# Will this change to a Trainium2 kernel pass its check?

The kernel runs 3 model parts in a row (tinystar, lstm, stablelm) on the 8 cores of one Trainium2 chip. It is written with Tile and Bass and kept as a source tree under src/, which a build step joins into one file. The check builds it, runs it in the instruction-level simulator with the race detector on, and compares the outputs with a reference. The source before the change passes.

## The change

~~~diff
--- a/src/common/stream.py
+++ b/src/common/stream.py
@@ -15,7 +15,7 @@
         self.core, self.items, self.next, self.slot, self.count = core, list(items), 0, 0, 0
         self.landed = [core.tc.alloc_semaphore(f"landed{i}") for i in range(SEMAPHORES)]
         self.tiles, self.marks, self.gate, self.sections = {}, {}, None, []
-    def open(self, name, marks):
+    def open(self, name, marks=(None, None)):
         self.marks[name], self.marks[name + "+"] = marks
     def start(self, name):
         while name not in self.tiles:
@@ -33,7 +33,7 @@
         item, core = self.items[self.next], self.core
         self.next += 1
         if isinstance(item, Gate):
-            self.gate = self.marks[item.name]
+            self.gate = self.marks[item.name] or self.gate
             return
         if item.spot is None:
             spot, at = "ring", self.slot % SLOTS * SLOT
--- a/src/late.py
+++ b/src/late.py
@@ -1,8 +1,8 @@
 from src.stablelm.layer import Attention
 from src.tinystar import handover
 LATE = """
-    d0 r0 d1 k2  r1 p0 d2 k1  s r2 d3 k1 b1 b1  r3 b3 b1 b1 k2 b1 o d4 p2 r4 k4 d5 p3 r5 k3 b1  b1 p4 b1 b1
-    b1 d6 m6 y b2 p5  d7 r7 p6 v c b1 p7
+    d0 r0 k2 d1  r1 p0 d2 k1  s r2 d3 k2 b1 k2 b1  r3 b3 b1 b1 d4 b1 o k2 p2 r4 k2 d5 b1  b1 p3 b1 b1
+    r5 d6 p4 b1 m6 y d7 b2 p5  r7 p6 v c b1 p7
 """
 def late_layers(core, lstm, keys, angles, y0, outs):
     attention = kept = last = None
--- a/src/loads.py
+++ b/src/loads.py
@@ -12,17 +12,14 @@
     kv1, q1, o1, up1, down1 = tinystar.loads(ins, 1)
     return [
         kv0, q0,
-        Gate("kv0"), o0, *up0, *down0,
-        Gate("h0"), kv1, q1, o1,
-        Gate("sums0"), up1[0],
-        Gate("kv1"), up1[1], *down1, w_in, w_back, keys[0],
-        Gate("h1"), *keys[1:4],
-        Gate("xt"), lstm_o, *keys[4:6], sq,
-        Gate("state0"), sk,
-        Gate("state1"), keys[6],
-        Gate("state2"), sv, *keys[7:9],
-        Gate("state3"), *keys[9:12],
-        Gate("state4"), *keys[12:], *values[0:2],
-        Gate("state5"), so, *values[2:],
+        Gate("kv0"), o0, *up0, *down0, *keys[0:2],
+        Gate("h0"), kv1, q1, *keys[2:4],
+        Gate("sums0"), o1, keys[4],
+        Gate("kv1"), *up1, *down1, w_in,
+        Gate("h1"), w_back, keys[5],
+        Gate("sums1"), lstm_o,
+        Gate("xt"), *keys[6:8], sq, sk, sv, *keys[8:], *values[0:2], so,
+        Gate("qkv"), *values[2:8],
+        Gate("scores0"), *values[8:],
     ]
 
--- a/src/lstm/layer.py
+++ b/src/lstm/layer.py
@@ -33,8 +33,6 @@
         self.gates[t].recur(self.states[t], self.w_back)
         self.cell, mine = self.gates[t].close(self.cell, self.gate_bias)
         self.states[t + 1] = following.share(mine)
-        if t > 4:
-            self.core.stream.run_ahead(20)
     def project(self, t):
         part, place = self.input.part_of(t)
         if place == 0:
--- a/src/schedule.py
+++ b/src/schedule.py
@@ -41,6 +41,7 @@
                 first.append(lstm_weights.turn_gate_biases(core, "up"))
             elif norm == "a1":
                 core.stable_gains.turn("total")
+                keys.turn_groups(1, "SS")
             elif norm == "m1":
                 keys.turn_groups(1, "SS")
         x, lstm_input = tinystar.run(core, x, load_rest, idle)
@@ -48,7 +49,8 @@
         lstm_input.send_first(y0)
         keys.role = "late"
         core.nc.scalar.preload_act_table(ACT.Exp)
-        keys.turn_groups(2)
+        core.stream.run_ahead(30)
+        keys.turn_groups(3)
         core.warm(6, "rows")
         late_layers(core, Lstm(core, *first, late[1], lstm_input), keys, late[2], y0, outs)
 
--- a/src/stablelm/layer.py
+++ b/src/stablelm/layer.py
@@ -35,6 +35,8 @@
         project.rotated(core, bank[:, i, :], angles, qk[:, i, :, :], name)
     value = arena.bank("odd", [P, MINE], F32, name="sv_bank")
     project.project(core, h, "v", value[:])
+    core.stream.open("qkv")
+    core.stream.run_ahead(20)
     yield
     project.turned_queries(core, qk[:, 0, :, :], queries)
     yield
--- a/src/stablelm/scores.py
+++ b/src/stablelm/scores.py
@@ -34,6 +34,8 @@
     out = core.arena.tile("scores", [P, SEQS, 4], F32, name="scores")
     for half in range(SEQS // HALF):
         score_half(core, keys, queries, out, half)
+        core.stream.open(f"scores{half}")
+        core.stream.run_ahead(20)
         yield
     return out
 
--- a/src/tinystar/attend.py
+++ b/src/tinystar/attend.py
@@ -105,6 +105,8 @@
                     self.spread_tops(after)
                 self.weights(after, first)
             self.gather_values(b, j)
+            if n > max(TOPS):
+                self.core.warm(1, "wide", turn=n)
             if j == 0 and n:
                 self.turn(blocks[n - 1][0])
             if j == 2 * b + 1:
--- a/src/tinystar/output.py
+++ b/src/tinystar/output.py
@@ -4,7 +4,7 @@
 HALVES = columns(WIDTH, WIDTH // 2)
 def attention_output(core, i, x, mix):
     w, nc = core.stream.get(f"o{i}"), core.nc
-    core.warm(6, "total")
+    core.warm(4, "total")
     for turn, (lo, hi) in enumerate(HALVES):
         bank = core.arena.bank("queries", [P, WIDTH // 2], F32, turn=turn, name=f"o{i}_bank{turn}")
         pairs = [(mix[:, k, :], w[:, k, lo:hi]) for k in range(PAIRS)]
~~~

## Review

The change edits the weight stream's gate handling, the load order, the late schedule and several run-ahead points. This first look opens src/common/stream.py to find how a gate, a slot and a landed semaphore are set and what a missing mark would do.

~~~text
$ cat -n src/common/stream.py | sed -n '1,80p'
1	from src.common.order import wait_for
2	from src.common.ring import SLOT, SLOTS
3	from src.common.types import BF16
4	SEMAPHORES = 12
5	IN_FLIGHT = 4
6	RUN = 4608
7	class Load:
8	    def __init__(self, name, shape, parts, spot=None, at=0, run=RUN):
9	        self.name, self.shape, self.parts, self.spot, self.at, self.run = name, shape, parts, spot, at, run
10	class Gate:
11	    def __init__(self, name):
12	        self.name = name
13	class Stream:
14	    def __init__(self, core, items):
15	        self.core, self.items, self.next, self.slot, self.count = core, list(items), 0, 0, 0
16	        self.landed = [core.tc.alloc_semaphore(f"landed{i}") for i in range(SEMAPHORES)]
17	        self.tiles, self.marks, self.gate, self.sections = {}, {}, None, []
18	    def open(self, name, marks):
19	        self.marks[name], self.marks[name + "+"] = marks
20	    def start(self, name):
21	        while name not in self.tiles:
22	            self._step()
23	    def run_ahead(self, count):
24	        for _ in range(count):
25	            if self.next == len(self.items) or (isinstance(self.items[self.next], Gate) and self.items[self.next].name not in self.marks):
26	                return
27	            self._step()
28	    def get(self, name, ahead=4):
29	        self.start(name)
30	        self.run_ahead(ahead)
31	        return self.tiles[name]
32	    def _step(self):
33	        item, core = self.items[self.next], self.core
34	        self.next += 1
35	        if isinstance(item, Gate):
36	            self.gate = self.marks[item.name]
37	            return
38	        if item.spot is None:
39	            spot, at = "ring", self.slot % SLOTS * SLOT
40	            self.slot += 1
41	        else:
42	            spot, at = item.spot, item.at
43	        tile = core.arena.tile(spot, item.shape, BF16, at=at, name=f"w_{item.name}")
44	        landed = self.landed[self.count % SEMAPHORES]
45	        self.count += 1
46	        done = {(landed, 16 * len(item.parts)): [tile[:]]}
47	        with core.tc.tile_critical(name=f"load_{item.name}", done=done) as section:
48	            for pick, source in item.parts:
49	                core.nc.sync.dma_start(out=pick(tile), in_=source, max_dma_last_dim=item.run).then_inc(landed, 16)
50	        if self.gate is not None:
51	            wait_for(core.tc, section, self.gate.ins.name, "bulk loads wait for the exchange")
52	        self.sections.append(section)
53	        if len(self.sections) > IN_FLIGHT:
54	            wait_for(core.tc, section, self.sections[-1 - IN_FLIGHT].name, "an exchange queues behind loads in flight")
55	        self.tiles[item.name] = tile
56	def whole(tile):
57	    return tile[:]
~~~

Lines 18 to 37 show that a gate with no mark stops run_ahead but raises a key error under start; with the change, an empty mark keeps the earlier gate. This grep asks where every Load is built, with which spot and offset, and where stream calls open, start, get and run_ahead stand.

~~~text
$ grep -rnE 'Load\(|stream\.(open|start|get|run_ahead)|\.open\(|run_ahead|Gate\(|SLOTS?\b' src
src/tinystar/handover.py:29:        self.core.stream.open("xt", self.send(0, self.exchange, 0))
src/tinystar/output.py:6:    w, nc = core.stream.get(f"o{i}"), core.nc
src/tinystar/layer.py:44:            core.stream.start("up00")
src/tinystar/project.py:21:    w = core.stream.get(f"kv{i}")
src/tinystar/project.py:29:    core.stream.open(f"kv{i}", exchange.send(mine[:], "R (j m) f -> S (R m) j f", sizes={"m": 16}))
src/tinystar/project.py:32:    w = core.stream.get(f"q{i}")
src/tinystar/weights.py:9:    kv = Load(f"kv{i}", [P, KT, 2 * HEAD], [
src/tinystar/weights.py:13:    q = Load(f"q{i}", [P, KT, WIDTH], [(whole, spread(w["q"]))])
src/tinystar/weights.py:14:    o = Load(f"o{i}", [P, KT, WIDTH], [(whole, w["o"].rearrange("(k p) n -> p k n", p=P))])
src/tinystar/weights.py:18:        ups.append(Load(f"up{i}{j}", [P, KT, WIDTH], [(whole, spread(w["up"][:, cut]))]))
src/tinystar/weights.py:19:        downs.append(Load(f"down{i}{j}", [P, KT, WIDTH], [(whole, spread(w["down"][cut, :]))]))
src/tinystar/ffn.py:34:    core.stream.open(f"h{i}", exchange.send(h[:], 0))
src/tinystar/ffn.py:36:    ups = [core.stream.get(f"up{i}{j}", ahead=0) for j in range(CHUNKS)]
src/tinystar/ffn.py:37:    downs = [core.stream.get(f"down{i}{j}", ahead=0) for j in range(CHUNKS)]
src/tinystar/ffn.py:38:    core.stream.run_ahead(4)
src/tinystar/ffn.py:45:    core.stream.open(f"sums{i}", exchange.send(partial[:], 1))
src/tinystar/ffn.py:47:    core.stream.run_ahead(4)
src/schedule.py:22:        core.stream.start("q0")
src/common/stream.py:2:from src.common.ring import SLOT, SLOTS
src/common/stream.py:23:    def run_ahead(self, count):
src/common/stream.py:30:        self.run_ahead(ahead)
src/common/stream.py:39:            spot, at = "ring", self.slot % SLOTS * SLOT
src/common/plan.py:1:from src.common.ring import SLOT, SLOTS
src/common/plan.py:27:KEYS = lay(RING, [("ring", SLOT * (SLOTS + 1))])
src/common/plan.py:29:lay(RING + SLOT * SLOTS, tinystar.IN_RING, KEYS)
src/common/ring.py:1:SLOT = 9216
src/common/ring.py:2:SLOTS = 7
src/lstm/step.py:46:        self.core.stream.open(f"state{self.t}", self.exchange.send(mine[:], "R p f -> S p R f", part=self.part))
src/lstm/output.py:28:    core.stream.open("rows", exchange.send(flat, "R (c j) f -> S (j c) R f", sizes={"c": 8}))
src/lstm/layer.py:12:        self.w_in, self.w_back, self.w_o = stream.get("w_in"), stream.get("w_back"), stream.get("lstm_o")
src/lstm/layer.py:25:            self.core.stream.open(f"state{t}", self.input.send(ahead, following.exchange, 1))
src/lstm/layer.py:37:            self.core.stream.run_ahead(20)
src/lstm/weights.py:12:        Load("w_in", [P, KT, 4, P], gate_blocks(ins["lstm_w_in"], pid), "ring", WEIGHTS["w_in"]),
src/lstm/weights.py:13:        Load("w_back", [P, KT, 4, P], gate_blocks(ins["lstm_w_back"], pid), "ring", WEIGHTS["w_back"]),
src/lstm/weights.py:14:        Load("lstm_o", [P, KT, P], [(whole, ins["lstm_w_o"][:, :].rearrange("(k p) n -> p k n", p=P))], "ring", WEIGHTS["lstm_o"]),
src/loads.py:15:        Gate("kv0"), o0, *up0, *down0,
src/loads.py:16:        Gate("h0"), kv1, q1, o1,
src/loads.py:17:        Gate("sums0"), up1[0],
src/loads.py:18:        Gate("kv1"), up1[1], *down1, w_in, w_back, keys[0],
src/loads.py:19:        Gate("h1"), *keys[1:4],
(55 lines in all)
~~~

src/lstm/weights.py lines 12 to 14 put w_in, w_back and lstm_o at fixed ring offsets, while src/common/ring.py gives SLOT 9216 and SLOTS 7. How does src/common/plan.py lay the ring, the keys, the values and the late tensors?

~~~text
$ cat -n src/common/plan.py | sed -n '1,80p'
1	from src.common.ring import SLOT, SLOTS
2	from src.lstm import plan as lstm
3	from src.stablelm import plan as stablelm
4	from src.tinystar import plan as tinystar
5	SBUF_BYTES = 192 * 1024
6	BANK_BYTES = 2048
7	SPOTS = {}
8	BANKS = tinystar.BANKS | lstm.BANKS | stablelm.BANKS
9	def lay(first, table, limit=SBUF_BYTES):
10	    for name, size in table:
11	        assert name not in SPOTS and first % 32 == 0, name
12	        SPOTS[name] = (first, size)
13	        first += size
14	    assert first <= limit, f"{table[-1][0]} ends at {first}, {first - limit} bytes too far"
15	    return first
16	RING = lay(0, [
17	    ("fixed", 32),
18	    ("consts", 2688),
19	    ("gains", 384),
20	    ("stable_gains", 128),
21	    ("angles", 32),
22	    ("rows_late", 2560),
23	    ("small", 1024),
24	    *lstm.FIXED,
25	    *stablelm.FIXED,
26	])
27	KEYS = lay(RING, [("ring", SLOT * (SLOTS + 1))])
28	WORK = lay(KEYS, [("keys", 65536)])
29	lay(RING + SLOT * SLOTS, tinystar.IN_RING, KEYS)
30	lay(WORK, tinystar.WORK)
31	lay(WORK, lstm.WORK + stablelm.WORK)
32	GAP = RING + stablelm.GAP
33	lay(GAP, stablelm.EARLY, GAP + stablelm.GAP_BYTES)
34	lay(GAP, stablelm.LATE, GAP + stablelm.GAP_BYTES)
35	for table in (tinystar.SHARED, stablelm.SHARED):
36	    for spot, owner in table.items():
37	        SPOTS[spot] = SPOTS[owner]
~~~

This look asks how src/late.py turns the letters of the LATE string into steps, since the change reorders them.

~~~text
$ cat -n src/late.py | sed -n '1,60p'
1	from src.stablelm.layer import Attention
2	from src.tinystar import handover
3	LATE = """
4	    d0 r0 d1 k2  r1 p0 d2 k1  s r2 d3 k1 b1 b1  r3 b3 b1 b1 k2 b1 o d4 p2 r4 k4 d5 p3 r5 k3 b1  b1 p4 b1 b1
5	    b1 d6 m6 y b2 p5  d7 r7 p6 v c b1 p7
6	"""
7	def late_layers(core, lstm, keys, angles, y0, outs):
8	    attention = kept = last = None
9	    for piece in LATE.split():
10	        kind, _, value = piece[0], None, piece[1:]
11	        if kind == "d":
12	            lstm.drive(int(value))
13	        elif kind == "r":
14	            lstm.step(int(value))
15	        elif kind == "m":
16	            everywhere, firsts = attention.open_outs()
17	            firsts = [lstm.open_rows(2, 5), lstm.open_rows(5, 8), *firsts]
18	            attention.exchange = last = lstm.step_with_last_exchange(int(value), everywhere, firsts)
19	        elif kind == "p":
20	            lstm.project(int(value))
21	        elif kind == "s":
22	            lstm.share()
23	            attention = Attention(core, keys, angles, lstm.early)
24	        elif kind == "k":
25	            keys.turn_groups(int(value), "SS" if attention else "VS")
26	        elif kind == "b":
27	            attention.emit(int(value))
28	        elif kind == "w":
29	            core.warm(int(value), "odd")
30	        elif kind == "o":
31	            kept = handover.send_output(core, y0)
32	        elif kind == "c":
33	            lstm.store_early(outs[1])
34	            handover.store_output(core, kept, outs[0])
35	        elif kind == "y":
36	            last.send_to_first({0: lstm.rows[:, 2:5, :]})
37	        elif kind == "v":
38	            lstm.store(outs[1])
39	    last.send_to_first({1: lstm.rows[:, 5:8, :], 2: attention.mine[:]})
40	    attention.store(outs[2])
41	    lstm.store(outs[1])
~~~

src/common/plan.py lines 27 to 34 lay an eight-slot ring, the TinyStar IN_RING table over its eighth slot, the keys after it, and a GAP inside the ring; src/late.py lines 9 to 38 turn letters into steps. Where do the value loads and GAP tensors lie in src/stablelm/plan.py?

~~~text
$ cat -n src/stablelm/plan.py | sed -n '1,60p'
1	FIXED = [("stable_gains_rows", 2048)]
2	WORK = [
3	    ("y0", 1536),
4	    ("values", 8192),
5	    ("sx", 2048),
6	    ("query_blocks", 2048),
7	    ("v_new", 512),
8	    ("scores", 2048),
9	    ("top", 256),
10	    ("spread_max", 512),
11	]
12	SHARED = {"weight_sums": "smix_all", "y2_mine": "v_new", "smix": "spread_max"}
13	WEIGHTS = {"sk": 0, "sv": 8192, "so": 16384, "sq": 64512}
14	GAP, GAP_BYTES = 24576, 20480
15	EARLY = [
16	    ("sxn", 2048),
17	    ("sh", 4096),
18	    ("qk", 1024),
19	    ("turning", 1024),
20	    ("product", 1024),
21	    ("angles_cast", 64),
22	]
23	LATE = [
24	    ("shifted", 2048),
25	    ("weight_blocks", 4096),
26	    ("new_diagonal", 1024),
27	    ("srec", 2048),
28	    ("smix_half", 2048),
29	    ("smix_all", 4096),
30	    ("y2", 4096),
31	]
32	BANKS = {"late": (5, 1, 2), "qk": (7, 1, 1), "odd": (4, 1, 1)}
33	def values_spot(group):
34	    if group < 2:
35	        return "values", 4096 * group
36	    if group < 4:
37	        return "ring", WEIGHTS["sq"] + 4096 * (group - 2)
38	    return ("ring", 4096 * (group - 4)) if group < 8 else ("keys", 4096 * (group - 8))
~~~

src/stablelm/plan.py lines 33 to 38 put value groups 2 and 3 over sq, groups 4 to 7 over ring bytes 0 to 16383, which hold sk and sv, and groups 8 to 15 over the keys. Which docs lines state how tiles with an offset wait for older tiles on the same bytes?

~~~text
$ grep -rnE 'offset=|same bytes|overlapping|shadow|manual_schedule|older tile|tile_critical' docs
(library or docs, not printed)
~~~

The grep pointed to the Tile page, docs/trainium-docs/programming-models/02-tile.md, lines 48 to 62 on offsets and lines 118 to 180 on critical sections. What happens when an older tile is used after a newer tile on its bytes?

~~~text
$ cat -n docs/trainium-docs/programming-models/02-tile.md | sed -n '46,92p'
(library or docs, not printed)
~~~

Line 48 says that the first write of an SBUF or PSUM tile with an offset waits for the last use of each tile that was written before it on those bytes; line 64 and, for reused pools, lines 85 to 87 name cases left to the kernel. Where Tile sees the users, a collision likely appears as a stall or a cycle. An open hazard is the SP queue blocked by hoisted loads. Does src/common/exchange.py let a later load know when a send has finished reading its source and when remote writes have landed?

~~~text
$ cat -n src/common/exchange.py | sed -n '1,80p'
1	from concourse import mybir
2	from concourse.libnrt import ArmIdentity, PhysicalAddress, logical_to_physical_core_id
3	from concourse.replica_groups import get_dma_mask_from_physical
4	from src.common.types import CORES, GROUP
5	def route(arm, to):
6	    phys = logical_to_physical_core_id(arm.logical - arm.logical % CORES + to, arm.node_id_4)
7	    target = PhysicalAddress.from_phys(phys, arm.node_id_4)
8	    return target.pnc, target.rid, get_dma_mask_from_physical(arm.pa.phys, target.phys)
9	def arriving_on_first():
10	    sums = {}
11	    for k in range(128):
12	        _, _, mask = route(arm := ArmIdentity(k, n=128), 0)
13	        sums.setdefault(arm.logical - arm.logical % CORES, []).append(bin(mask).count("1"))
14	    (total,) = {sum(counts) for counts in sums.values()}
15	    return total
16	def arriving_from_partner():
17	    arms = [ArmIdentity(k, n=128) for k in range(128)]
18	    (count,) = {bin(route(arm, arm.logical % CORES ^ 1)[2]).count("1") for arm in arms}
19	    return count
20	class Exchange:
21	    def __init__(self, core, outs=(), firsts=(), stream=None):
22	        self.core, self.outs, self.firsts, self.left = core, list(outs), list(firsts), len(outs) + len(firsts)
23	        self.local_inc = core.nc.gpsimd.remote_dma_broadcast_local_sem_inc
24	        ties = {} if outs else dict(alternate_barrier_sems=True)
25	        shared = [*self.outs, *(out for out, _ in self.firsts)]
26	        stream = stream if outs else "first"
27	        self.manager = core.tc.collective(replica_groups=GROUP, shared_outs=shared, sems=2 * self.left, stream=stream, **ties)
28	        self.collective = self.manager.__enter__()
29	    def _sent(self):
30	        self.left -= 1
31	        if not self.left:
32	            self.manager.__exit__(None, None, None)
33	    def send(self, mine, pattern, sizes=None, part=0):
34	        cc, out = self.collective, self.outs[part]
35	        recv, local = cc.sems[2 * part : 2 * part + 2]
36	        inc = cc.remote_dma_broadcast_einops(out, mine, remote_sem=recv, repeat=pattern, sizes=sizes, local_sem=local)
37	        sent = cc.wait_inc(local, self.local_inc, acquire_for_writing=[mine])
38	        arrived = cc.wait_inc(recv, inc, acquire=[out])
39	        self._sent()
40	        return sent, arrived
41	    def send_to_first(self, parts):
42	        cc = self.collective
43	        for arm in self.core.tc.SwitchCoreId([mybir.EngineType.Pool], n=128):
44	            rank = arm.logical % CORES
45	            pid, routing_id, mask = route(arm, 0)
46	            for n, mine in parts.items():
47	                recv, local = cc.sems[2 * (len(self.outs) + n) : 2 * (len(self.outs) + n) + 2]
48	                at = dict(pid=pid, routing_id=routing_id, dma_engine_mask=mask)
49	                cc.remote_dma(self.firsts[n][1](rank), mine, remote_sem=recv, local_sem=local, **at)
50	                cc.wait_inc(local, bin(mask).count("1"), acquire_for_writing=[mine])
51	                if rank == 0:
52	                    cc.wait_inc(recv, arriving_on_first(), acquire=[self.firsts[n][0]])
53	        for _ in parts:
54	            self._sent()
55	class PairExchange:
56	    def __init__(self, core, outs):
57	        self.core, self.outs, self.left = core, list(outs), len(outs)
58	        self.manager = core.tc.collective(replica_groups=GROUP, shared_outs=self.outs, sems=2 * self.left, stream="first", alternate_barrier_sems=True)
59	        self.collective = self.manager.__enter__()
60	    def send(self, mine, part):
61	        cc = self.collective
62	        recv, local = cc.sems[2 * part : 2 * part + 2]
63	        for arm in self.core.tc.SwitchCoreId([mybir.EngineType.Pool], n=128):
64	            pid, routing_id, mask = route(arm, arm.logical % CORES ^ 1)
65	            cc.remote_dma(self.outs[part], mine, remote_sem=recv, local_sem=local, pid=pid, routing_id=routing_id, dma_engine_mask=mask)
66	        sent = cc.wait_inc(local, arriving_from_partner(), acquire_for_writing=[mine])
67	        arrived = cc.wait_inc(recv, arriving_from_partner(), acquire=[self.outs[part]])
68	        self.left -= 1
69	        if not self.left:
70	            self.manager.__exit__(None, None, None)
71	        return sent, arrived
72	def store_on_first(core, engine, out, source):
73	    engine.dma_start(out=out, in_=source, cond=core.pid < 1)
~~~

src/common/exchange.py lines 36 to 40 declare the local send count and the arrivals and name both tiles, so a reuse of either tile sees its end, while a load behind a gate is ordered on the mark of the local send, not on that of the arrival (src/common/stream.py lines 19 and 36). This look asks where src/lstm/plan.py places the LSTM tensors.

~~~text
$ cat -n src/lstm/plan.py | sed -n '1,40p'
1	FIXED = [("state", 3072), ("cell", 768), ("state_mine", 384), ("h0", 2048), ("c0", 256), ("lstm_b_o", 256), ("gate_bias", 32)]
2	WORK = [
3	    ("xt", 9216),
4	    ("x_mine", 1536),
5	    ("step", 3456),
6	    ("y1_mine", 2048),
7	    ("y1", 4096),
8	]
9	WEIGHTS = {"w_in": 46080, "w_back": 54272, "lstm_o": 62464}
10	BANKS = {"gates": (0, 1, 3), "rows": (3, 1, 1)}
~~~

This look asks where src/tinystar/plan.py places the TinyStar work tensors and which spots are shared, since values 0 and values 1 move ahead over them.

~~~text
$ cat -n src/tinystar/plan.py | sed -n '1,40p'
1	WORK = [
2	    ("kt", 4096),
3	    ("vo", 2048),
4	    ("qt", 3072),
5	    ("x", 3072),
6	    ("xn", 1536),
7	    ("h", 1536),
8	    ("kv_all", 2048),
9	    ("pt", 3072),
10	    ("mix", 1536),
11	    ("mixed", 768),
12	    ("hid", 6144),
13	    ("rows", 9728),
14	    ("wkv", 1536),
15	]
16	IN_RING = [("h_in", 1536), ("partial", 3072), ("partial_in", 3072)]
17	SHARED = {"const_raw": "hid", "kv": "mixed", "x_first": "mix", "gains_rows": "x", "y0t": "hid"}
18	BANKS = {
19	    "wide": (0, 2, 2),
20	    "queries": (0, 1, 2),
21	    "turn_keys": (2, 1, 2),
22	    "narrow": (4, 1, 3),
23	    "total": (7, 1, 1),
24	    "up": (4, 1, 4),
25	    "up_in": (0, 1, 4),
26	    "down_in": (4, 1, 2),
27	    "down": (6, 1, 2),
28	}
~~~

This look asks how src/tinystar/handover.py sends each part of the LSTM input and which tiles hold the source.

~~~text
$ cat -n src/tinystar/handover.py | sed -n '1,60p'
1	from src.common.exchange import Exchange, store_on_first
2	from src.common.types import BF16, P
3	from src.tinystar.config import KT, TOKENS, WIDTH
4	FIRST, STEP = 32, 12
5	PARTS = [(0, 2), *((t, t + 1) for t in range(2, 8))]
6	def round_output(core, x):
7	    y0 = core.arena.tile("y0", [P, WIDTH], BF16, name="y0")
8	    core.nc.vector.tensor_copy(y0[:], x[:])
9	    return y0
10	class Input:
11	    def __init__(self, core):
12	        self.core, self.tiles, self.packed, at = core, [], [], 0
13	        for first, stop in PARTS:
14	            n = STEP * (stop - first)
15	            self.tiles.append(core.arena.tile("xt", [P, 8, KT, n], BF16, at=at, name=f"xt{first}"))
16	            at += 16 * KT * n
17	        self.exchange = Exchange(core, [self.out(0)])
18	    def out(self, part):
19	        return self.tiles[part][:].rearrange("p r k m -> p r (k m)")
20	    def send_first(self, y0):
21	        arena, nc, at = self.core.arena, self.core.nc, 0
22	        bank = arena.bank("narrow", [P, KT, TOKENS], BF16, turn=0, name="y0t_bank")
23	        for k in range(KT):
24	            nc.tensor.transpose(bank[:, k, :], y0[:, k * P : (k + 1) * P], self.core.consts.eye[:])
25	        lo, hi = FIRST, FIRST + STEP * PARTS[0][1]
26	        first = arena.tile("y0t", [P, KT, hi - lo], BF16, at=0, name="y0t_first")
27	        nc.vector.tensor_copy(first[:], bank[:, :, lo:hi])
28	        self.packed = [first[:].rearrange("p k m -> p (k m)")]
29	        self.core.stream.open("xt", self.send(0, self.exchange, 0))
30	        rest = arena.tile("y0t", [P, len(PARTS) - 1, KT, STEP], BF16, at=512, name="y0t_rest")
31	        nc.vector.tensor_copy(rest[:], bank[:, :, hi:].rearrange("p k (t m) -> p t k m", m=STEP))
32	        self.packed += [rest[:, i].rearrange("p k m -> p (k m)") for i in range(len(PARTS) - 1)]
33	    def send(self, part, exchange, place):
34	        return exchange.send(self.packed[part], "R p f -> S p R f", part=place)
35	    def part_of(self, t):
36	        return next((i, t - first) for i, (first, stop) in enumerate(PARTS) if t < stop)
37	    def at(self, t, k):
38	        part, place = self.part_of(t)
39	        return self.tiles[part][:, :, k % KT, STEP * place : STEP * (place + 1)]
40	def send_output(core, y0):
41	    rows = core.nc.dram_tensor("y0_first", [8 * P, WIDTH], BF16)
42	    slots = rows[:, :].rearrange("(m c) d -> c m d", c=8)
43	    Exchange(core, firsts=[(rows[:, :], lambda rank: slots[rank])]).send_to_first({0: y0[:]})
44	    return rows
45	def store_output(core, rows, out):
46	    store_on_first(core, core.nc.sync, out[:, :], rows[:, :])
~~~

src/tinystar/plan.py lines 1 to 17 with src/lstm/plan.py and src/stablelm/plan.py put values 0 at work bytes 21888 to 25983, over y0t_rest, whose last send is written in step 5. The hoisted values 0 now precedes branches over core ids. Which docs lines say whether such a branch waits for instructions written before it?

~~~text
$ grep -rnE 'Switch.*(schedul|order|wait|before|Deadlock)|Deadlock detected|before an? .?If|(block|arm)s? .*(schedul|traced)' docs/trainium-docs/programming-models/02-tile.md
(library or docs, not printed)
~~~

The grep pointed to 02-tile.md line 99, where an If block is scheduled as one unit, and to lines 204 and 206, which speak of a manual_schedule region: a Switch inside it stays where it was written, and an instruction that needs a pool slot freed only by a later one on its engine stops the compile. Whether a Switch holds the SP queue in its place stays open. The hazard that weighs most is values 0 hoisted over y0t_rest ahead of the branch in the o piece. Does the check refuse or stop the changed kernel on that wait?

## Verdict

1. The change loads keys earlier, reorders LATE, and puts run_ahead(30) before the late layers.
2. Silent overwrite by a hoisted load: by line 48 of the Tile page (02-tile.md), the first write of an SBUF or PSUM tile with an offset waits for the last use of each tile that was written before it on those bytes, so where Tile sees the users a collision likely appears as a stall or a cycle; taken as closed.
3. Loads and tile reuse behind a send: exchange.py lines 36 to 40 declare the local send count and the arrivals and name both tiles, so a reuse of either tile sees its end; a load behind a gate is ordered on the mark of the local send, not on that of the arrival; closed for tile reuse.
4. values 0 occupies work bytes 21888 to 25983 (lstm WORK 20352 plus y0 1536). y0t shares hid at 22784, so y0t_rest at 512 further lies inside.
5. The last part of y0t_rest is sent in step 5 (lstm/layer.py line 25). Formerly values 0 followed Gate state4, likely issued by run_ahead inside step 5. Now it follows xt and is issued before step 0, so it parks SP until step 5.
6. Between them stands the o piece, whose send_to_first opens a Switch (exchange.py line 43). Inside a manual_schedule region a Switch stays where it was written (02-tile.md line 204).
7. If that place binds SP, the branch waits for values 0, which waits for the later send: a cycle, and so a deadlock. Those lines leave the binding open; it is weighed as likely.
8. Unread: the attention mix, the row exchange, the FFN.

Forecast: deadlock.

## The check

~~~text
tile_stack_tinystar_lstm_stablelm.py: 44 modules, 1552 lines
E   concourse.bass_interp.DeadlockException: Deadlock detected!
E   Tile state5_3768 (needed by I-3769, InstRemoteDMABroadcastHostgenTriggerAnt from src/common/exchange.py:28) is waiting for a slot of tag 'offset=8384 bytes=1536 bufs=1 align_bytes=32' of pool 'arena' (bufs=1); all of that tag's slots are held by state3_2826.
E   Tile w_values0_2449 (needed by I-5721, InstRemoteWaitInc from src/common/stream.py:47) is waiting for a slot of tag 'offset=176864 bytes=4096 bufs=1 align_bytes=32' of pool 'arena' (bufs=1); live tiles on the bytes of that tag's free slots: y0t_rest_2378.
E   If the tiles on a line above must be live at the same time, raise bufs= for their tag or give some of them another tag.
E   If tiles on the same bytes must be live at the same time, give one of them other bytes, for example with offset= or a larger ring window.
Core 0 deadlocked waiting for tile slot state5_3768 (space=SB, bytes=196608, tag=Some("offset=8384 bytes=1536 bufs=1 align_bytes=32_arena_95")) in I-3769
Core 0 deadlocked waiting for tile slot w_values0_2449 (space=SB, bytes=524288, tag=Some("offset=176864 bytes=4096 bufs=1 align_bytes=32_arena_95")) in I-5721
(cores stuck: [0]; every core's waits and its program are in check.log)
1 failed
~~~

## Finding the cause

The check names two stalled tiles: values 0 waits for y0t_rest, as weighed, and state5 waits for state3. What do the lines of check.log say about the stuck instructions and the Switch of the o piece?

~~~text
$ grep -rnE 'I-3769|I-5721|state3|Switch|[Bb]lock|stuck|waiting|y0t_rest' check.log
2:INFO:   [tile-sched] seeded slot tags at schedule_block entry: 154
3:Core 0, ins I-5722, InstNoOp from src/common/stream.py:47 deadlocked waiting for instruction I-5721, InstRemoteWaitInc from src/common/stream.py:47 to start in instruction I-5722
4:Core 0, ins I-2451, BassTileCriticalSection from src/common/stream.py:47 deadlocked waiting for instruction I-5721, InstRemoteWaitInc from src/common/stream.py:47 to start in instruction I-2451
5:Core 0, ins I-2451, BassTileCriticalSection from src/common/stream.py:47 deadlocked waiting for instruction I-5722, InstNoOp from src/common/stream.py:47 to start in instruction I-2451
6:Core 0, ins I-2453, InstRemoteWaitInc from src/common/stream.py:47 deadlocked waiting for instruction I-5721, InstRemoteWaitInc from src/common/stream.py:47 to complete in instruction I-2453
7:Core 0, ins I-2453, InstRemoteWaitInc from src/common/stream.py:47 deadlocked waiting for instruction I-2451, BassTileCriticalSection from src/common/stream.py:47 to start in instruction I-2453
8:Core 0, ins I-5723, InstNoOp from src/common/stream.py:47 deadlocked waiting for instruction I-2451, BassTileCriticalSection from src/common/stream.py:47 to start in instruction I-5723
9:Core 0, ins I-5723, InstNoOp from src/common/stream.py:47 deadlocked waiting for instruction I-2453, InstRemoteWaitInc from src/common/stream.py:47 to start in instruction I-5723
10:Core 0, ins I-5724, InstRemoteWaitInc from src/common/stream.py:47 deadlocked waiting for instruction I-2453, InstRemoteWaitInc from src/common/stream.py:47 to complete in instruction I-5724
11:Core 0, ins I-5724, InstRemoteWaitInc from src/common/stream.py:47 deadlocked waiting for instruction I-5723, InstNoOp from src/common/stream.py:47 to start in instruction I-5724
12:Core 0, ins I-5726, InstRemoteWaitInc from src/common/stream.py:47 deadlocked waiting for instruction I-5724, InstRemoteWaitInc from src/common/stream.py:47 to start in instruction I-5726
13:Core 0, ins I-5727, InstNoOp from src/common/stream.py:47 deadlocked waiting for instruction I-5723, InstNoOp from src/common/stream.py:47 to start in instruction I-5727
14:Core 0, ins I-5727, InstNoOp from src/common/stream.py:47 deadlocked waiting for instruction I-5726, InstRemoteWaitInc from src/common/stream.py:47 to start in instruction I-5727
15:Core 0, ins I-2456, BassTileCriticalSection from src/common/stream.py:47 deadlocked waiting for instruction I-5727, InstNoOp from src/common/stream.py:47 to start in instruction I-2456
16:Core 0, ins I-2456, BassTileCriticalSection from src/common/stream.py:47 deadlocked waiting for instruction I-5726, InstRemoteWaitInc from src/common/stream.py:47 to start in instruction I-2456
17:Core 0, ins I-2458, InstRemoteWaitInc from src/common/stream.py:47 deadlocked waiting for instruction I-5726, InstRemoteWaitInc from src/common/stream.py:47 to complete in instruction I-2458
[cut]
~~~

Lines 3 to 41 of check.log show one SP chain that starts at the wait I-5721 before load section I-2451 and holds each later load; nothing there names the branch yet. Which instructions from other source files wait for this chain or for a branch, in the written form "from src/... deadlocked"?

~~~text
$ grep -rnE 'from src/(lstm|tinystar|stablelm|late|schedule|common/(exchange|pipe|core|order|transpose))[^ ]* deadlocked waiting for instruction I-[0-9]+, [A-Za-z]+ from src/common/stream|(Switch|If|Block)[A-Za-z]* .*deadlocked|deadlocked .*(Switch|Branch|TileIf|Block)' check.log
110:Core 0, ins I-5778, InstNoOp from src/common/pipe.py:18 deadlocked waiting for instruction I-5763, InstNoOp from src/common/stream.py:47 to start in instruction I-5778
845:Core 0, ins I-5838, InstNoOp from src/common/pipe.py:18 deadlocked waiting for instruction I-5823, InstNoOp from src/common/stream.py:47 to start in instruction I-5838
1385:Core 0, ins I-5849, InstRemoteWaitInc from src/common/pipe.py:18 deadlocked waiting for instruction I-2453, InstRemoteWaitInc from src/common/stream.py:47 to complete in instruction I-5849
1387:Core 0, ins I-5850, InstRemoteWaitInc from src/common/pipe.py:18 deadlocked waiting for instruction I-2458, InstRemoteWaitInc from src/common/stream.py:47 to complete in instruction I-5850
1389:Core 0, ins I-5851, InstRemoteWaitInc from src/common/pipe.py:18 deadlocked waiting for instruction I-3188, InstRemoteWaitInc from src/common/stream.py:47 to complete in instruction I-5851
1391:Core 0, ins I-5852, InstRemoteWaitInc from src/common/pipe.py:18 deadlocked waiting for instruction I-3193, InstRemoteWaitInc from src/common/stream.py:47 to complete in instruction I-5852
1393:Core 0, ins I-5853, InstRemoteWaitInc from src/common/pipe.py:18 deadlocked waiting for instruction I-3198, InstRemoteWaitInc from src/common/stream.py:47 to complete in instruction I-5853
1395:Core 0, ins I-5854, InstRemoteWaitInc from src/common/pipe.py:18 deadlocked waiting for instruction I-3203, InstRemoteWaitInc from src/common/stream.py:47 to complete in instruction I-5854
1397:Core 0, ins I-5855, InstRemoteWaitInc from src/common/pipe.py:18 deadlocked waiting for instruction I-3208, InstRemoteWaitInc from src/common/stream.py:47 to complete in instruction I-5855
1399:Core 0, ins I-5856, InstRemoteWaitInc from src/common/pipe.py:18 deadlocked waiting for instruction I-3213, InstRemoteWaitInc from src/common/stream.py:47 to complete in instruction I-5856
1413:Core 0, ins I-5861, InstNoOp from src/common/pipe.py:18 deadlocked waiting for instruction I-5823, InstNoOp from src/common/stream.py:47 to start in instruction I-5861
1445:Core 0, ins I-4349, InstRemoteWaitInc from src/common/pipe.py:18 deadlocked waiting for instruction I-3208, InstRemoteWaitInc from src/common/stream.py:47 to complete in instruction I-4349
1446:Core 0, ins I-4349, InstRemoteWaitInc from src/common/pipe.py:18 deadlocked waiting for instruction I-2453, InstRemoteWaitInc from src/common/stream.py:47 to complete in instruction I-4349
1448:Core 0, ins I-4349, InstRemoteWaitInc from src/common/pipe.py:18 deadlocked waiting for instruction I-3213, InstRemoteWaitInc from src/common/stream.py:47 to complete in instruction I-4349
1450:Core 0, ins I-4349, InstRemoteWaitInc from src/common/pipe.py:18 deadlocked waiting for instruction I-2458, InstRemoteWaitInc from src/common/stream.py:47 to complete in instruction I-4349
[cut]
~~~

Line 110 of check.log shows a NoOp of a pipe section, I-5778, waiting on a stream NoOp, I-5763. What stands before the stream NoOp, I-5763?

~~~text
$ cat -n check.log | sed -n '92,150p'
92	Core 0, ins I-3208, InstRemoteWaitInc from src/common/stream.py:47 deadlocked waiting for instruction I-3206, BassTileCriticalSection from src/common/stream.py:47 to start in instruction I-3208
93	Core 0, ins I-5758, InstNoOp from src/common/stream.py:47 deadlocked waiting for instruction I-3206, BassTileCriticalSection from src/common/stream.py:47 to start in instruction I-5758
94	Core 0, ins I-5758, InstNoOp from src/common/stream.py:47 deadlocked waiting for instruction I-3208, InstRemoteWaitInc from src/common/stream.py:47 to start in instruction I-5758
95	Core 0, ins I-5759, InstRemoteWaitInc from src/common/stream.py:47 deadlocked waiting for instruction I-3208, InstRemoteWaitInc from src/common/stream.py:47 to complete in instruction I-5759
96	Core 0, ins I-5759, InstRemoteWaitInc from src/common/stream.py:47 deadlocked waiting for instruction I-5758, InstNoOp from src/common/stream.py:47 to start in instruction I-5759
97	Core 0, ins I-5761, InstRemoteWaitInc from src/common/stream.py:47 deadlocked waiting for instruction I-5759, InstRemoteWaitInc from src/common/stream.py:47 to start in instruction I-5761
98	Core 0, ins I-5762, InstNoOp from src/common/stream.py:47 deadlocked waiting for instruction I-5758, InstNoOp from src/common/stream.py:47 to start in instruction I-5762
99	Core 0, ins I-5762, InstNoOp from src/common/stream.py:47 deadlocked waiting for instruction I-5761, InstRemoteWaitInc from src/common/stream.py:47 to start in instruction I-5762
100	Core 0, ins I-3211, BassTileCriticalSection from src/common/stream.py:47 deadlocked waiting for instruction I-5743, InstNoOp from src/common/stream.py:47 to complete in instruction I-3211
101	Core 0, ins I-3211, BassTileCriticalSection from src/common/stream.py:47 deadlocked waiting for instruction I-5744, InstRemoteWaitInc from src/common/stream.py:47 to complete in instruction I-3211
102	Core 0, ins I-3211, BassTileCriticalSection from src/common/stream.py:47 deadlocked waiting for instruction I-5762, InstNoOp from src/common/stream.py:47 to start in instruction I-3211
103	Core 0, ins I-3211, BassTileCriticalSection from src/common/stream.py:47 deadlocked waiting for instruction I-5761, InstRemoteWaitInc from src/common/stream.py:47 to start in instruction I-3211
104	Core 0, ins I-3213, InstRemoteWaitInc from src/common/stream.py:47 deadlocked waiting for instruction I-5761, InstRemoteWaitInc from src/common/stream.py:47 to complete in instruction I-3213
105	Core 0, ins I-3213, InstRemoteWaitInc from src/common/stream.py:47 deadlocked waiting for instruction I-3211, BassTileCriticalSection from src/common/stream.py:47 to start in instruction I-3213
106	Core 0, ins I-5763, InstNoOp from src/common/stream.py:47 deadlocked waiting for instruction I-3213, InstRemoteWaitInc from src/common/stream.py:47 to start in instruction I-5763
[cut]
~~~

This grep asks what the instructions numbered shortly before I-3769 wait for.

~~~text
$ grep -rnE 'ins I-37[0-9][0-9],|ins I-36[0-9][0-9],|ins I-35[0-9][0-9],' check.log
263:Core 0, ins I-3717, InstMatmult from src/stablelm/cache.py:25 deadlocked waiting for instruction I-5782, InstRemoteWaitInc from src/common/pipe.py:18 to start in instruction I-3717
264:Core 0, ins I-3718, InstMatmult from src/stablelm/cache.py:25 deadlocked waiting for instruction I-3717, InstMatmult from src/stablelm/cache.py:25 to start in instruction I-3718
265:Core 0, ins I-3719, InstMatmult from src/stablelm/cache.py:25 deadlocked waiting for instruction I-3718, InstMatmult from src/stablelm/cache.py:25 to start in instruction I-3719
266:Core 0, ins I-3719, InstMatmult from src/stablelm/cache.py:25 deadlocked waiting for instruction I-3717, InstMatmult from src/stablelm/cache.py:25 to start in instruction I-3719
267:Core 0, ins I-3720, InstMatmult from src/stablelm/cache.py:25 deadlocked waiting for instruction I-3717, InstMatmult from src/stablelm/cache.py:25 to start in instruction I-3720
268:Core 0, ins I-3720, InstMatmult from src/stablelm/cache.py:25 deadlocked waiting for instruction I-3719, InstMatmult from src/stablelm/cache.py:25 to start in instruction I-3720
269:Core 0, ins I-3720, InstMatmult from src/stablelm/cache.py:25 deadlocked waiting for instruction I-3718, InstMatmult from src/stablelm/cache.py:25 to start in instruction I-3720
270:Core 0, ins I-3721, InstMatmult from src/stablelm/cache.py:25 deadlocked waiting for instruction I-3717, InstMatmult from src/stablelm/cache.py:25 to start in instruction I-3721
271:Core 0, ins I-3721, InstMatmult from src/stablelm/cache.py:25 deadlocked waiting for instruction I-3719, InstMatmult from src/stablelm/cache.py:25 to start in instruction I-3721
272:Core 0, ins I-3721, InstMatmult from src/stablelm/cache.py:25 deadlocked waiting for instruction I-3718, InstMatmult from src/stablelm/cache.py:25 to start in instruction I-3721
273:Core 0, ins I-3721, InstMatmult from src/stablelm/cache.py:25 deadlocked waiting for instruction I-3720, InstMatmult from src/stablelm/cache.py:25 to start in instruction I-3721
274:Core 0, ins I-3722, InstMatmult from src/stablelm/cache.py:25 deadlocked waiting for instruction I-3717, InstMatmult from src/stablelm/cache.py:25 to start in instruction I-3722
275:Core 0, ins I-3722, InstMatmult from src/stablelm/cache.py:25 deadlocked waiting for instruction I-3721, InstMatmult from src/stablelm/cache.py:25 to start in instruction I-3722
276:Core 0, ins I-3722, InstMatmult from src/stablelm/cache.py:25 deadlocked waiting for instruction I-3719, InstMatmult from src/stablelm/cache.py:25 to start in instruction I-3722
277:Core 0, ins I-3722, InstMatmult from src/stablelm/cache.py:25 deadlocked waiting for instruction I-3718, InstMatmult from src/stablelm/cache.py:25 to start in instruction I-3722
278:Core 0, ins I-3722, InstMatmult from src/stablelm/cache.py:25 deadlocked waiting for instruction I-3720, InstMatmult from src/stablelm/cache.py:25 to start in instruction I-3722
[cut]
~~~

This look asks which engines a pipe section takes in src/common/pipe.py, since its line 18 stands in the stuck list.

~~~text
$ cat -n src/common/pipe.py | sed -n '1,50p'
1	from contextlib import contextmanager
2	ENGINES = ("tensor", "scalar", "vector")
3	class Pipe:
4	    def __init__(self, core):
5	        self.core, self.count, self.tiles = core, dict.fromkeys(ENGINES, 0), {}
6	    def step(self, engine, instruction):
7	        instruction.then_inc(self.core.pipe_semaphores[engine], 1)
8	        self.count[engine] += 1
9	        return self.count[engine]
10	    def wait(self, engine, other, value):
11	        if value > 0:
12	            getattr(self.core.nc, engine).wait_ge(self.core.pipe_semaphores[other], value)
13	    def finished(self, engine, *tiles):
14	        self.tiles.setdefault((engine, self.count[engine]), []).extend(t[:] for t in tiles)
15	@contextmanager
16	def pipe(core, name):
17	    body, done = Pipe(core), {}
18	    with core.tc.tile_critical(name=name, done=done):
19	        yield body
20	        for (engine, value), tiles in body.tiles.items():
21	            done[core.pipe_semaphores[engine], value] = tiles
~~~

Line 110 of check.log shows a NoOp of a pipe section behind the stream chain, and line 263 a matmul of src/stablelm/cache.py line 25 behind a wait of a pipe section; neither names a Switch. Line 18 of pipe.py opens such a section. Does anything in src use the wkv spot besides the two kv loads, so that y0t could lie there, away from values 0?

~~~text
$ grep -rnE 'wkv|y0t|"hid"|"rows"|SHARED' src
src/tinystar/handover.py:22:        bank = arena.bank("narrow", [P, KT, TOKENS], BF16, turn=0, name="y0t_bank")
src/tinystar/handover.py:26:        first = arena.tile("y0t", [P, KT, hi - lo], BF16, at=0, name="y0t_first")
src/tinystar/handover.py:30:        rest = arena.tile("y0t", [P, len(PARTS) - 1, KT, STEP], BF16, at=512, name="y0t_rest")
src/tinystar/plan.py:12:    ("hid", 6144),
src/tinystar/plan.py:13:    ("rows", 9728),
src/tinystar/plan.py:14:    ("wkv", 1536),
src/tinystar/plan.py:17:SHARED = {"const_raw": "hid", "kv": "mixed", "x_first": "mix", "gains_rows": "x", "y0t": "hid"}
src/tinystar/weights.py:12:    ], spot="wkv")
src/tinystar/ffn.py:35:    own, other = (arena.tile("hid", [P, BLOCKS, TOKENS], BF16, at=3072 * n, name=f"hid{i}{n}") for n in range(2))
src/schedule.py:27:        core.rows = Rows(core, "rows", tinystar_weights.row_vectors(ins), core.nc.scalar)
src/schedule.py:54:        core.warm(6, "rows")
src/common/plan.py:35:for table in (tinystar.SHARED, stablelm.SHARED):
src/lstm/output.py:18:    bank = core.arena.bank("rows", [SEQS, P], F32, name=f"y1_{t}_bank")
src/lstm/output.py:25:    exchange = Exchange(core, [rows[:].rearrange("s r t u -> s r (t u)")], stream="rows")
src/lstm/output.py:28:    core.stream.open("rows", exchange.send(flat, "R (c j) f -> S (j c) R f", sizes={"c": 8}))
src/lstm/plan.py:10:BANKS = {"gates": (0, 1, 3), "rows": (3, 1, 1)}
src/stablelm/plan.py:12:SHARED = {"weight_sums": "smix_all", "y2_mine": "v_new", "smix": "spread_max"}
~~~

The grep shows wkv used in src by the two kv loads of src/tinystar/weights.py line 12 and its plan entry, so nothing late names it. The patch moves y0t from hid to wkv. Does the build now order values 0, the scores section and the later sends?

The message names values 0 waiting for y0t_rest, and state5 waiting for state3. y0t shares hid at work offset 22784 and y0t_rest starts 512 further; values 0 spans 21888 to 25983. The change moves values 0 behind Gate xt in src/loads.py and issues it through run_ahead(30) in src/schedule.py, before step 0, while the last part of y0t_rest is sent in step 5 (src/lstm/layer.py line 25). SP stops at values 0. The scores section of src/common/pipe.py line 18 waits for that SP chain (check.log lines 106 to 111), key transposes on PE wait for the section (line 263), and project 2, which likely reads state3, comes behind them, so step 4 and step 5 never send. The lines cited here name no Switch.

~~~diff
--- a/src/tinystar/plan.py
+++ b/src/tinystar/plan.py
@@ -14,7 +14,7 @@
     ("wkv", 1536),
 ]
 IN_RING = [("h_in", 1536), ("partial", 3072), ("partial_in", 3072)]
-SHARED = {"const_raw": "hid", "kv": "mixed", "x_first": "mix", "gains_rows": "x", "y0t": "hid"}
+SHARED = {"const_raw": "hid", "kv": "mixed", "x_first": "mix", "gains_rows": "x", "y0t": "wkv"}
 BANKS = {
     "wide": (0, 2, 2),
     "queries": (0, 1, 2),
~~~

The build likely succeeds and the check likely passes: y0t needs 512 plus 864, or 1376, of the 1536 bytes of wkv at 38656, while the StableLM work ends at 37504. Values 0 should then meet finished TinyStar tiles, and SP should no longer wait for step 5.

~~~text
tile_stack_tinystar_lstm_stablelm.py: 44 modules, 1552 lines
Relative error of output 0 in the simulator: 4.515e-03
Relative error of output 1 in the simulator: 4.834e-03
Relative error of output 2 in the simulator: 5.906e-03
1 passed
~~~

## Why

The changed src/loads.py puts values 0 behind Gate xt, and run_ahead(30) in src/schedule.py issues it before step 0. Its bytes overlap y0t_rest, whose last part is sent in step 5; the build's scheduler reports values 0 waiting for y0t_rest. In check.log a NoOp of a pipe section, likely that of scores half 0, waits for a NoOp of the stream (line 110), and a matmul of stablelm/cache.py waits for a pipe wait (line 263); those lines name no Switch. The way on to step 5, through project 2 and state5, is likely, not isolated. Moving y0t alone from hid to wkv passed, which bears out the overlap.

In these runs, values 0 failed when issued before step 0 onto bytes of y0t_rest; it held early with y0t elsewhere, and behind Gate state4 on those bytes.

Read before the verdict: src/common/stream.py:1-80, src/common/plan.py:1-80, src/late.py:1-60, src/stablelm/plan.py:1-60, docs/trainium-docs/programming-models/02-tile.md:46-92, src/common/exchange.py:1-80, src/lstm/plan.py:1-40, src/tinystar/plan.py:1-40, src/tinystar/handover.py:1-60.
